# Will this change to a Trainium2 kernel pass its check?

The kernel runs 3 model parts in a row (gemma, jetmoe, whisper) on the 8 cores of one Trainium2 chip. It is written with Tile and Bass and kept as a source tree under src/, which a build step joins into one file. The check builds it, runs it in the instruction-level simulator with the race detector on, and compares the outputs with a reference. The source before the change passes.

## The change

~~~diff
--- a/src/gemma/finish.py
+++ b/src/gemma/finish.py
@@ -5,13 +5,10 @@
 from src.gemma.config import D
 NEXT_D, NEXT_EPS = 2048, 1e-5
 LEAD = 2
-PIECES = [(0, 0, SPLIT), (1, 0, SPLIT)]
+PIECES = [(0, 640), (640, SPLIT)]
 def open_gather(kit):
-    every, at = [], 0
-    for k, (_, lo, hi) in enumerate(PIECES):
-        n = hi - lo + (LEAD if k == 0 else 0)
-        every.append(kit.arena.tile("x3_all", [P, 4, n], BF16, at=at))
-        at += -(-n * 8 // 32) * 32
+    first = LEAD + PIECES[0][1]
+    every = [kit.arena.tile("x3_all", [P, 8, n], BF16, at=at) for n, at in ((first, 0), (SPLIT - PIECES[0][1], 16 * first))]
     kit.exchange.open(every)
     kit.keep(x3_all=every)
 def finish(kit):
@@ -31,14 +28,14 @@
     total = norms.pair_sum(nc, arena, kit.consts, 4, small[:, 5:6])
     norms.rstd(nc, kit.consts, small[:, 6:7], total[:], NEXT_D, NEXT_EPS)
     norms.split_float(nc, x3[:, 0:1], x3[:, 1:2], small[:, 6:7])
-    for k, (h, lo, hi) in enumerate(PIECES):
-        lead = LEAD if k == 0 else 0
-        send = x3[64 * h : 64 * h + 64, LEAD + lo - lead : LEAD + hi]
-        kit.exchange.gather(kit["x3_all"][k][:], send, "R (j p) f -> S (R p) j f", {"j": 4})
+    for k, (lo, hi) in enumerate(PIECES):
+        send = x3[:, LEAD + lo - (LEAD if k == 0 else 0) : LEAD + hi]
+        kit.exchange.gather(kit["x3_all"][k][:], send, "R (k p) f -> S (R p) k f", {"k": 8})
     kit.keep(x3=rows)
 def store(kit):
     out = kit.outs[0].rearrange("(j p) d -> p j d", p=P)
-    for (h, lo, hi), piece in zip(PIECES, kit["x3_all"]):
-        first = h * SPLIT + lo
-        kit.nc.sync.dma_start(out=out[:, :, first : first + hi - lo], in_=piece[:, :, lo - hi :])
+    for (lo, hi), piece in zip(PIECES, kit["x3_all"]):
+        for h in range(2):
+            first = h * SPLIT + lo
+            kit.nc.sync.dma_start(out=out[:, :, first : first + hi - lo], in_=piece[:, 4 * h : 4 * h + 4, lo - hi :])
 
--- a/src/jetmoe/combine.py
+++ b/src/jetmoe/combine.py
@@ -16,8 +16,13 @@
         for i, lo, width in parts_of(D, h):
             cols = slice(h * SPLIT + lo, h * SPLIT + lo + width)
             ps = kit.arena.bank(banks[(3 * h + i) % len(banks)], [P, width])
-            group(nc, ps[:], [(lhsT, rhs[:, cols]) for lhsT, rhs in pairs])
-            nc.vector.tensor_tensor(send[:, lo : lo + width], ps[:], extra[:, max(0, j - 1), cols], op=ALU.add)
+            products, more = [(lhsT, rhs[:, cols]) for lhsT, rhs in pairs], extra[:, max(0, j - 1), cols]
+            if j == 0:
+                group(nc, ps[:], products)
+                nc.vector.tensor_tensor(send[:, lo : lo + width], ps[:], more, op=ALU.add)
+            else:
+                group(nc, ps[:], [*products, (kit.consts.ident[:], more)])
+                nc.scalar.copy(out=send[:, lo : lo + width], in_=ps[:])
             if i == 2:
                 self.sums.send(j, h, send)
             yield
@@ -29,7 +34,7 @@
     def tail(self):
         for j in range(1, BLOCKS):
             for h in range(2):
-                yield from self.piece(j, h, (4, 5))
+                yield from self.piece(j, h, (5, 6))
         self.kit.stream.free("j_sd", "j_extra1")
     def fold(self, blocks, banks):
         return self.sums.fold([(j, h) for j in blocks for h in range(2)], banks)
--- a/src/jetmoe/finish.py
+++ b/src/jetmoe/finish.py
@@ -16,6 +16,7 @@
     for i, acc in enumerate(sums):
         cols = slice(i * STEP, (i + 1) * STEP)
         kit.nc.vector.tensor_tensor(x4[:, cols], acc[:], x4[:, cols], op=ALU.add)
+    gather_all(kit)
 def gather_all(kit):
     x4, every = kit["x4"], kit["x4_all"]
     for half in range(2):
--- a/src/jetmoe/gather.py
+++ b/src/jetmoe/gather.py
@@ -13,16 +13,19 @@
         self.hTe = self.kit.arena.tile("j_hTe", [P, DC, SLOTS], BF16)
         self.evac = Evacuate(self.kit.nc, "va")
         self.kit.keep(j_hTe=self.hTe)
-    def normalize(self, k, half, lo, hi):
-        nc, piece = self.kit.nc, self.kit["x3_all"][k]
+    def normalize(self, k, lo, hi):
+        nc, piece, blocks = self.kit.nc, self.kit["x3_all"][k], []
+        lead = piece.shape[2] - (hi - lo)
         if k == 0:
-            nc.vector.tensor_tensor(self.scale[:], piece[:, :, 0], piece[:, :, 1], op=ALU.add)
-        first, lead = half * SPLIT + lo, piece.shape[2] - (hi - lo)
-        n = min(hi - lo, D - first)
-        for j in range(4):
-            out, rows = self.h[:, j, first : first + n], piece[:, j, lead : lead + n]
-            nc.vector.tensor_scalar(out, rows, self.scale[:, j : j + 1], None, op0=ALU.mult)
-        return range(first // P, (first + n) // P)
+            nc.vector.tensor_tensor(self.scale[:], piece[:, :4, 0], piece[:, :4, 1], op=ALU.add)
+        for half in range(2):
+            first = half * SPLIT + lo
+            n = min(hi - lo, D - first)
+            for j in range(4):
+                out, rows = self.h[:, j, first : first + n], piece[:, 4 * half + j, lead : lead + n]
+                nc.vector.tensor_scalar(out, rows, self.scale[:, j : j + 1], None, op0=ALU.mult)
+            blocks += range(first // P, (first + n) // P)
+        return blocks
     def gather(self, c):
         kit, nc = self.kit, self.kit.nc
         ps = kit.arena.bank(c % 4, [P, SLOTS])
--- a/src/schedule.py
+++ b/src/schedule.py
@@ -100,9 +100,7 @@
     return combine
 def whisper(kit, combine):
     self_attn.attend(kit)
-    moe_finish.tail(kit, combine.fold([1, 2, 3], (5, 6, 7)))
     whisper_setup.open_cross(kit)
-    moe_finish.gather_all(kit)
-    cross_attn.attend(kit)
+    cross_attn.attend(kit, lambda: moe_finish.tail(kit, combine.fold([1, 2, 3], (5, 6, 7))))
     whisper_mlp.run(kit)
 
--- a/src/whisper/cross_attn.py
+++ b/src/whisper/cross_attn.py
@@ -3,12 +3,13 @@
 from src.whisper import rows
 from src.whisper.config import DC, E, HC, HEADS, N, SCALE, head
 MAX_AT, LOW_AT, ROW = HC + HEADS, HC + 2 * HEADS, HC + 3 * HEADS
-def attend(kit):
+def attend(kit, before_scores):
     nc, arena, stream = kit.nc, kit.arena, kit.stream
     hT = rows.normed_turned(kit, kit["w_x5"][:], "w_g_c", "w_b_c")
     kit.keep(w_xc=rows.plus_bias(kit, "w_xc", kit["w_x5"][:], "w_b_co"))
     qT = queries(kit, stream.take("w_cq"), hT)
     stream.free("w_cq")
+    before_scores()
     om = arena.tile("w_om", [N, ROW], BF16)
     high = om[:, MAX_AT : MAX_AT + HEADS]
     maxima(kit, qT, high)
--- a/src/whisper/rows.py
+++ b/src/whisper/rows.py
@@ -11,17 +11,19 @@
     return turned(kit, "w_hT", hn[:], kit[bias], kit[gain])
 def turned(kit, name, rows, bias, gain=None):
     nc, arena = kit.nc, kit.arena
-    flipped = arena.bank(0, [P, DC, N], BF16)
     columns = rows.rearrange("t (p c) -> t c p", c=DC)
-    for c in range(DC):
-        nc.tensor.transpose(flipped[:, c, :], columns[:, c, :], kit.consts.ident[:N, :N])
     out = arena.tile(name, [P, DC, N], BF16)
-    evac = Evacuate(nc, "va")
-    for c in range(DC):
-        if gain is None:
-            evac.shifted(out[:, c, :], flipped[:, c, :], bias[:, c : c + 1])
-        else:
-            evac.affine(out[:, c, :], flipped[:, c, :], gain[:, c : c + 1], bias[:, c : c + 1])
+    for engine, bank, first, last in (("a", 4, 0, 4), ("v", 0, 4, DC)):
+        flipped = arena.bank(bank, [P, last - first, N], BF16)
+        for c in range(first, last):
+            nc.tensor.transpose(flipped[:, c - first, :], columns[:, c, :], kit.consts.ident[:N, :N])
+        evac = Evacuate(nc, engine)
+        for c in range(first, last):
+            args = out[:, c, :], flipped[:, c - first, :]
+            if gain is None:
+                evac.shifted(*args, bias[:, c : c + 1])
+            else:
+                evac.affine(*args, gain[:, c : c + 1], bias[:, c : c + 1])
     return out
 def full_width(kit, pairs, first_bank):
     out = []
--- a/src/whisper/self_attn.py
+++ b/src/whisper/self_attn.py
@@ -5,9 +5,8 @@
 def project(kit):
     nc, arena, stream = kit.nc, kit.arena, kit.stream
     x = kit["w_x"][:N, :]
-    hT = rows.normed_turned(kit, x, "w_g_a", "w_b_a", fill=4)
+    hT = rows.normed_turned(kit, x, "w_g_a", "w_b_a", fill=2)
     kit.stream.resume(kit["w_stats_read"])
-    kit.keep(w_xa=rows.plus_bias(kit, "w_xa", x, "w_b_o"))
     qT = rows.heads(kit, "w_qT", stream.take("w_q"), hT, kit["w_b_q"], 1)
     kT = rows.heads(kit, "w_kT", stream.take("w_k"), hT, kit["w_b_k"], 2)
     v = arena.tile("w_v", [N, HC], BF16)
@@ -41,7 +40,7 @@
     nc, arena = kit.nc, kit.arena
     qT, kT, v = project(kit)
     p = softmax(kit, qT, kT)
-    kit.fill(5)
+    kit.fill(4)
     flipped = arena.bank(3, [P, HEADS, N], BF16)
     for i in range(HEADS):
         nc.tensor.transpose(flipped[:N, i, :], p[:, i, :], kit.consts.ident[:N, :N])
@@ -58,6 +57,7 @@
         Evacuate(nc, "v").shifted(send[:n, m, :], mix[:n, m, :], kit["w_b_v"][:n, m : m + 1])
     every, y_all = kit["w_mixT_all"], kit["w_y_all"]
     kit.exchange.gather(every[:], send[:].rearrange("p m t -> p (m t)"), "R p f -> S p R f")
+    kit.keep(w_xa=rows.plus_bias(kit, "w_xa", kit["w_x"][:N, :], "w_b_o"))
     kit.fill(6)
     mixT = every[:].rearrange("p r (m t) -> p r m t", m=3)
     w = kit.stream.take("w_o")
~~~

## Review

The question is in what order the phases run in src/schedule.py and where the arena, the exchange and the buffers handed between the parts are defined.

~~~text
$ cat -n src/schedule.py | sed -n '1,80p'
1	from src.common import consts
2	from src.common.arena import Arena
3	from src.common.consts import Consts
4	from src.common.exchange import Exchange
5	from src.common.kit import Kit
6	from src.common.stream import RING_BYTES, Stream
7	from src.common.types import AF, BF16, P
8	from src.common.vectors import Vectors
9	from src.gemma import finish, mlp, plan, post, qkv, setup
10	from src.gemma.attention import Attention
11	from src.jetmoe import experts, overflow, routing
12	from src.jetmoe import finish as moe_finish
13	from src.jetmoe import plan as moe_plan
14	from src.jetmoe.combine import Combine
15	from src.jetmoe.gather import Rows
16	from src.jetmoe.shared import Shared
17	from src.whisper import cross_attn, memory, self_attn
18	from src.whisper import mlp as whisper_mlp
19	from src.whisper import plan as whisper_plan
20	from src.whisper import setup as whisper_setup
21	STAGES = ["setup", *plan.STAGES, *moe_plan.STAGES, *whisper_plan.STAGES, "end"]
22	HANDOVER = [
23	    ("x3", (2 + 1152) * 2, "g_out", "j_out"),
24	    ("x3_all", 18496, "g_down", "j_shared"),
25	    ("x4_all", 4 * 2048 * 2, "w_cross", "w_cross"),
26	]
27	def all_buffers():
28	    return consts.BUFFERS + plan.BUFFERS + moe_plan.BUFFERS + whisper_plan.BUFFERS + HANDOVER
29	def all_loads(ins, extra):
30	    whisper = whisper_plan.loads(ins)
31	    moe, late = moe_plan.loads(ins, extra)
32	    return plan.loads(ins, whisper[:2]) + moe + whisper[2:5] + [late] + whisper[5:]
33	def run(tc, ctx, ins, outs):
34	    nc = tc.nc
35	    arena = Arena(tc, ctx, STAGES, all_buffers(), RING_BYTES)
36	    extra = nc.dram_tensor("extra", [P, 4, 2048], BF16)
37	    stream = Stream(tc, arena, all_loads(ins, extra))
38	    kit = Kit(tc, nc, ins, outs, arena, Consts(nc, arena), stream, Exchange(tc), Vectors(nc, arena))
39	    kit.keep(j_extra=extra)
40	    with tc.manual_schedule():
41	        gemma(kit)
42	        whisper(kit, jetmoe(kit))
43	        kit.exchange.close()
44	def gemma(kit):
45	    setup.load_x(kit)
46	    setup.first_loads(kit)
47	    kit.stream.fill()
48	    setup.load_own(kit)
49	    kit.consts.finish()
50	    setup.masks(kit)
51	    qkv.project(kit)
52	    kit.keep(w_banks=(4, 7))
53	    kit.filler = memory.steps(kit)
54	    whisper_setup.load_first(kit)
55	    kit.fill()
56	    setup.late_loads(kit)
57	    routing.load(kit)
58	    whisper_setup.early(kit)
59	    Attention(kit).run()
60	    post.after_attention(kit)
61	    kit.fill(3)
62	    routing.route(kit)
63	    whisper_setup.load(kit)
64	    kit.keep(g_gm2=kit.vectors.ready("g_gm2", 1.0))
65	    overflow.clear(kit)
66	    kit.keep(w_banks=(0, 1))
67	    mlp.up(kit)
68	    whisper_setup.constants(kit)
69	    mlp.down(kit)
70	    kit.tc.mark_branch_hint_location(overflow.LABEL)
71	    finish.finish(kit)
72	    kit.fill(99)
73	def jetmoe(kit):
74	    rows = Rows(kit)
75	    overflow.overflow(kit, rows, finish.PIECES)
76	    rows.start()
77	    side = Shared(kit, rows.h)
78	    for k, piece in enumerate(finish.PIECES):
79	        for c in rows.normalize(k, *piece):
80	            rows.gather(c)
~~~

schedule.py line 2 imports the arena from src/common/arena.py, and the x3_all buffer has 18496 bytes. The question of this read is how tiles and banks are placed by the arena.

~~~text
$ cat -n src/common/arena.py | sed -n '1,53p'
1	import random
2	from concourse import bass
3	from src.common.types import BF16, F32, P, size_of
4	SBUF_BYTES = 207 * 1024
5	BANK_BYTES = 2048
6	BANKS = 8
7	def place_in_order(buffers, start):
8	    placed, at, top = [], {}, start
9	    for name, size, first, last in buffers:
10	        size = -(-size // 32) * 32
11	        offset = start
12	        for lo, hi in sorted((o, o + s) for o, s, f, l in placed if f <= last and first <= l):
13	            if offset + size <= lo:
14	                break
15	            offset = max(offset, hi)
16	        placed.append((offset, size, first, last))
17	        at[name], top = (offset, size), max(top, offset + size)
18	    return at, top
19	def lay_out(buffers, start, limit):
20	    assert len({b[0] for b in buffers}) == len(buffers) and all(b[2] <= b[3] for b in buffers)
21	    chance, best = random.Random(1), None
22	    for turn in range(2000):
23	        spread = turn % 40 / 20
24	        order = sorted(buffers, key=lambda b: -b[1] * (b[3] - b[2] + 1) ** (turn % 3 / 4) * (1 + chance.random() * spread))
25	        at, top = place_in_order(order, start)
26	        if top <= limit:
27	            return at
28	        best = min(top, best or top)
29	    raise AssertionError(f"arena: the buffers do not fit ({best} > {limit})")
30	class Arena:
31	    def __init__(self, tc, ctx, stages, buffers, ring_bytes):
32	        index = {s: i for i, s in enumerate(stages)}
33	        self.ring_at = 0
34	        self.at = lay_out([(n, b, index[f], index[l]) for n, b, f, l in buffers], ring_bytes, SBUF_BYTES)
35	        self.pool = ctx.enter_context(tc.tile_pool(name="arena", bufs=1))
36	        self.psum = ctx.enter_context(tc.tile_pool(name="banks", bufs=1, space=bass.MemoryType.PSUM))
37	        self.made = 0
38	    def _tag(self, name):
39	        self.made += 1
40	        return f"{name}_{self.made}"
41	    def tile(self, name, shape, dtype, part=0, parts=1, at=0):
42	        offset, size = self.at[name]
43	        step = size // parts // 32 * 32
44	        assert at % 32 == 0 and at + size_of(shape, dtype) <= step, (name, shape, step)
45	        tag = self._tag(name)
46	        return self.pool.tile(list(shape), dtype, name=tag, tag=tag, offset=offset + part * step + at)
47	    def raw(self, name, offset, shape, dtype):
48	        tag = self._tag(name)
49	        return self.pool.tile(list(shape), dtype, name=tag, tag=tag, offset=offset)
50	    def bank(self, i, shape=(P, 512), dtype=F32, banks=1):
51	        assert size_of(shape, dtype) <= banks * BANK_BYTES and i + banks <= BANKS
52	        tag = self._tag(f"bank{i}")
53	        return self.psum.tile(list(shape), dtype, name=tag, tag=tag, offset=i * BANK_BYTES)
~~~

Tiles get a fixed offset in one pool with a fresh tag each, and banks likewise. The fold of blocks 1 to 3 uses banks 5, 6 and 7 in the diff. The question of this read is how combine.py makes its pieces and which banks its tail uses.

~~~text
$ cat -n src/jetmoe/combine.py | sed -n '1,35p'
1	from src.common.matmul import group
2	from src.common.reduce import BLOCKS, SPLIT, RowSums, parts_of
3	from src.common.types import ALU, P
4	from src.jetmoe.config import D, SB
5	class Combine:
6	    def __init__(self, kit):
7	        self.kit = kit
8	        self.sums = RowSums(kit, "j", D)
9	    def piece(self, j, h, banks):
10	        kit, nc = self.kit, self.kit.nc
11	        back, y, extra = kit["j_back"], kit["j_y"], kit.stream.take("j_extra0" if j == 0 else "j_extra1")
12	        hid, t = kit["j_hid_head" if j == 0 else "j_hid_tail"], slice(j * P, (j + 1) * P)
13	        own = t if j == 0 else slice((j - 1) * P, j * P)
14	        pairs = ((back[:, 0, t], y[:, 0]), (hid[:, 1, own], y[:, 1]), (hid[:SB, 0, own], kit.stream.take("j_sd")[:SB, 0]))
15	        send = self.sums.send_tile(j, h)
16	        for i, lo, width in parts_of(D, h):
17	            cols = slice(h * SPLIT + lo, h * SPLIT + lo + width)
18	            ps = kit.arena.bank(banks[(3 * h + i) % len(banks)], [P, width])
19	            group(nc, ps[:], [(lhsT, rhs[:, cols]) for lhsT, rhs in pairs])
20	            nc.vector.tensor_tensor(send[:, lo : lo + width], ps[:], extra[:, max(0, j - 1), cols], op=ALU.add)
21	            if i == 2:
22	                self.sums.send(j, h, send)
23	            yield
24	    def head(self):
25	        for h in range(2):
26	            for _ in self.piece(0, h, (0, 1, 2, 3)):
27	                pass
28	        self.kit.stream.free("j_extra0")
29	    def tail(self):
30	        for j in range(1, BLOCKS):
31	            for h in range(2):
32	                yield from self.piece(j, h, (4, 5))
33	        self.kit.stream.free("j_sd", "j_extra1")
34	    def fold(self, blocks, banks):
35	        return self.sums.fold([(j, h) for j in blocks for h in range(2)], banks)
~~~

combine.py imports RowSums from src/common/reduce.py and hands its fold to it. The question of this read is how src/common/reduce.py sends and folds, and which engine waits for the sums.

~~~text
$ cat -n src/common/reduce.py | sed -n '1,53p'
1	from src.common.types import BF16, CORES, F32, P
2	SPLIT, STEP = 1152, 384
3	BLOCKS = 4
4	def half_width(width, h):
5	    return min(SPLIT, width - h * SPLIT)
6	def parts_of(width, h):
7	    return [(i, i * STEP, min(STEP, half_width(width, h) - i * STEP)) for i in range(3)]
8	def buffers(layer, first, last, sends=3, columns=SPLIT):
9	    return [(f"{layer}_send", sends * columns * 2, first, last), (f"{layer}_recv", 2 * BLOCKS * SPLIT * 2, first, last)]
10	class RowSums:
11	    def __init__(self, kit, layer, width, sends=3):
12	        self.kit, self.layer, self.width, self.sends = kit, layer, width, sends
13	        self.recv = {}
14	        for j in range(BLOCKS):
15	            for h in range(2):
16	                part = kit.arena.tile(f"{layer}_recv", [P, half_width(width, h)], BF16, part=2 * j + h, parts=2 * BLOCKS)
17	                self.recv[j, h] = part
18	        self.acc = None
19	    def open(self, *others):
20	        self.kit.exchange.open([*self.recv.values(), *others], len(self.recv) + 2 * len(others))
21	    def send_tile(self, j, h):
22	        return self.kit.arena.tile(f"{self.layer}_send", [P, half_width(self.width, h)], BF16, part=(2 * j + h) % self.sends, parts=self.sends)
23	    def send(self, j, h, rows):
24	        self.kit.exchange.scatter(self.recv[j, h][:], rows[:], "R (S p) f -> S (R p) f")
25	    def fold(self, steps, banks, first=True, last=True):
26	        kit = self.kit
27	        if first:
28	            self.acc = [kit.arena.bank(b, [P, STEP], F32) for b in banks]
29	        for k, (j, h) in enumerate(steps):
30	            for i, lo, n in parts_of(self.width, h):
31	                lhsT, rhs = kit.consts.fold[:, h * BLOCKS + j, :], self.recv[j, h][:, lo : lo + n]
32	                self.last = kit.nc.tensor.matmul(self.acc[i][:, :n], lhsT, rhs, start=first and k == 0, stop=last and k == len(steps) - 1)
33	        return self.acc
34	class ColumnSums(RowSums):
35	    def __init__(self, kit, layer, width, sends=2):
36	        self.kit, self.layer, self.width, self.sends = kit, layer, width, sends
37	        self.recv = {}
38	        for i in range(3):
39	            for h in range(2):
40	                self.recv[h, i] = kit.arena.tile(f"{layer}_recv", [P, BLOCKS, STEP], BF16, part=2 * i + h, parts=6)
41	        self.acc = None
42	    def send_tile(self, h, i):
43	        return self.kit.arena.tile(f"{self.layer}_send", [P, BLOCKS, STEP], BF16, part=(2 * i + h) % self.sends, parts=self.sends)
44	    def send(self, h, i, rows):
45	        flat = (t[:].rearrange("p j c -> p (j c)") for t in (self.recv[h, i], rows))
46	        self.kit.exchange.scatter(*flat, "R (S p) f -> S (R p) f")
47	    def fold(self, h, i, bank):
48	        kit = self.kit
49	        if h == 0:
50	            self.acc = [*(self.acc or []), kit.arena.bank(bank, [P, STEP], F32)]
51	        for j in range(BLOCKS):
52	            lhsT, rhs = kit.consts.fold[:, h * BLOCKS + j, :], self.recv[h, i][:, j, :]
53	            kit.nc.tensor.matmul(self.acc[i][:], lhsT, rhs, start=(h, j) == (0, 0), stop=(h, j) == (1, BLOCKS - 1))
~~~

The diff changes the two gathers of x3 and moves the gather of x4. The question of this read is how src/common/exchange.py opens, gathers and closes, and which semaphores its transfers use.

~~~text
$ cat -n src/common/exchange.py | sed -n '1,25p'
1	from src.common.types import CORES
2	GROUPS = [list(range(CORES))]
3	class Exchange:
4	    def __init__(self, tc):
5	        self.tc, self.context, self.cc, self.used = tc, None, None, 0
6	    def open(self, outs, sems=None):
7	        self.close()
8	        sems = len(outs) if sems is None else sems
9	        self.context = self.tc.collective(replica_groups=GROUPS, shared_outs=[o[:] for o in outs], sems=sems)
10	        self.cc, self.used = self.context.__enter__(), 0
11	    def close(self):
12	        if self.context is not None:
13	            self.context.__exit__(None, None, None)
14	            self.context = None
15	    def _sem(self):
16	        self.used += 1
17	        return self.cc.sems[self.used - 1]
18	    def scatter(self, recv, send, pattern):
19	        sem = self._sem()
20	        inc = self.cc.remote_dma_broadcast_einops(recv, send, remote_sem=sem, rearrange=pattern, sizes={"S": CORES})
21	        self.cc.wait_inc(sem, inc, acquire=[recv])
22	    def gather(self, recv, send, pattern, sizes=None):
23	        sem = self._sem()
24	        inc = self.cc.remote_dma_broadcast_einops(recv, send, remote_sem=sem, repeat=pattern, sizes=sizes or {})
25	        self.cc.wait_inc(sem, inc, acquire=[recv])
~~~

A scatter or gather sends on a semaphore of its own and announces the arrivals with wait_inc, which acquires recv. combine.py line 32 puts the tail on banks 4 and 5 in the old source. The question of this read is which banks src/whisper/rows.py uses and where it runs the filler steps.

~~~text
$ cat -n src/whisper/rows.py | sed -n '1,55p'
1	from src.common import norms
2	from src.common.matmul import Evacuate, group
3	from src.common.types import ALU, BF16, F32, P
4	from src.whisper.config import D, DC, EPS, N, PIECES
5	def normed_turned(kit, x, gain, bias, fill=0):
6	    nc, arena = kit.nc, kit.arena
7	    hn = arena.tile("w_hn", [N, D], BF16)
8	    read = norms.layer_norm(nc, kit.consts, arena.tile("w_stats", [N, 26], F32), x, PIECES, hn[:], EPS)
9	    kit.keep(w_stats_read=read)
10	    kit.fill(fill)
11	    return turned(kit, "w_hT", hn[:], kit[bias], kit[gain])
12	def turned(kit, name, rows, bias, gain=None):
13	    nc, arena = kit.nc, kit.arena
14	    flipped = arena.bank(0, [P, DC, N], BF16)
15	    columns = rows.rearrange("t (p c) -> t c p", c=DC)
16	    for c in range(DC):
17	        nc.tensor.transpose(flipped[:, c, :], columns[:, c, :], kit.consts.ident[:N, :N])
18	    out = arena.tile(name, [P, DC, N], BF16)
19	    evac = Evacuate(nc, "va")
20	    for c in range(DC):
21	        if gain is None:
22	            evac.shifted(out[:, c, :], flipped[:, c, :], bias[:, c : c + 1])
23	        else:
24	            evac.affine(out[:, c, :], flipped[:, c, :], gain[:, c : c + 1], bias[:, c : c + 1])
25	    return out
26	def full_width(kit, pairs, first_bank):
27	    out = []
28	    for i, (lo, hi) in enumerate(PIECES):
29	        ps = kit.arena.bank(first_bank + i, [P, hi - lo])
30	        group(kit.nc, ps[:N, :], pairs(lo, hi))
31	        out.append(ps)
32	    return out
33	def slice_to_all(kit, every, pairs, part, bank):
34	    ps = kit.arena.bank(bank, [P, 160])
35	    group(kit.nc, ps[:N, :], pairs)
36	    y = kit.arena.tile("w_y", [N, 160], BF16, part=part, parts=2)
37	    kit.nc.vector.tensor_copy(out=y[:], in_=ps[:N, :])
38	    kit.exchange.gather(every[:], y[:], "R p f -> S p R f")
39	def add_rows(kit, name, y, other):
40	    out = kit.arena.tile(name, [N, D], F32)
41	    kit.nc.vector.tensor_tensor(out[:], y[:].rearrange("t r f -> t (r f)"), other[:], op=ALU.add)
42	    return out
43	def plus_bias(kit, name, x, bias):
44	    out = kit.arena.tile(name, [N, D], F32)
45	    kit.nc.vector.tensor_tensor(out[:], x, kit[bias][:], op=ALU.add)
46	    return out
47	def heads(kit, name, w, hT, bias, bank):
48	    nc, arena = kit.nc, kit.arena
49	    ps = arena.bank(bank, [P, 3, N])
50	    out = arena.tile(name, [P, 3, N], BF16)
51	    for m, n in enumerate((P, P, 64)):
52	        group(nc, ps[:n, m, :], [(w[:, c, m * P : m * P + n], hT[:, c, :]) for c in range(DC)])
53	    nc.vector.tensor_tensor(out[:, :2, :], ps[:, :2, :], bias[:, :2].unsqueeze(2).to_broadcast([P, 2, N]), op=ALU.add)
54	    nc.vector.tensor_scalar(out[:64, 2, :], ps[:64, 2, :], bias[:64, 2:3], None, op0=ALU.add)
55	    return out
~~~

The diff now calls open_cross before the fold. The question of this read is which buffers and semaphores src/whisper/setup.py opens.

~~~text
$ cat -n src/whisper/setup.py | sed -n '1,44p'
1	from src.common.types import ALU, BF16, CORES, F32, P
2	from src.whisper.config import D, DC, FC, HC, HEADS, N
3	from src.whisper.plan import COLUMNS, RAGGED, ROWS
4	def load(kit):
5	    v, ins = kit.vectors, kit.ins
6	    for n in RAGGED[1:]:
7	        v.blocks(f"w_{n}", ins[f"whisper_{n}"], 3, 64)
8	    for n in COLUMNS:
9	        v.columns(f"w_{n}", ins[f"whisper_{n}"], DC)
10	    v.blocks("w_b_up", ins["whisper_b_up"], FC)
11	def load_first(kit):
12	    kit.vectors.blocks(f"w_{RAGGED[0]}", kit.ins[f"whisper_{RAGGED[0]}"], 3, 64)
13	def early(kit):
14	    kit.keep(w_b_ck=kit.vectors.ready("w_b_ck"))
15	def constants(kit):
16	    kit.keep(**{f"w_{n}": kit.vectors.ready(f"w_{n}") for n in (*COLUMNS, *RAGGED[1:], "b_up")})
17	    mask = kit.arena.tile("w_mask", [N, N], F32)
18	    kit.nc.gpsimd.memset(mask[:], 0.0)
19	    kit.nc.gpsimd.affine_select(out=mask[:], in_=mask[:], compare_op=ALU.is_ge, fill=-1e9, base=0, pattern=[[-1, N]], channel_multiplier=1)
20	    kit.keep(w_mask=mask)
21	def bias_rows(kit):
22	    for n in ROWS:
23	        t = kit.arena.tile(f"w_{n}", [N, D], BF16)
24	        kit.nc.gpsimd.dma_start(out=t[:], in_=kit.ins[f"whisper_{n}"][:].partition_broadcast(N))
25	        kit.keep(**{f"w_{n}": t})
26	def self_buffers(kit):
27	    arena = kit.arena
28	    kit.keep(
29	        w_x=arena.tile("w_x", [P, D], BF16),
30	        w_mixT_all=arena.tile("w_mixT_all", [P, CORES, 3 * N], BF16),
31	        w_y_all=arena.tile("w_y_all", [N, CORES, 160], BF16),
32	    )
33	    return kit["w_x"], kit["w_mixT_all"], kit["w_y_all"]
34	def open_cross(kit):
35	    arena = kit.arena
36	    kit.keep(
37	        x4_all=arena.tile("x4_all", [P, 4, 2048], BF16),
38	        w_om_all=arena.tile("w_om_all", [N, CORES, 3 * HEADS + HC], BF16),
39	        w_y2_all=arena.tile("w_y2_all", [N, CORES, 160], BF16),
40	        w_yrecv=arena.tile("w_yrecv", [P, D], BF16),
41	        w_y3_all=arena.tile("w_y3_all", [P, D], BF16),
42	    )
43	    names = ("x4_all", "w_om_all", "w_y2_all", "w_yrecv", "w_y3_all")
44	    kit.exchange.open([kit[n] for n in names], len(names) + 1)
~~~

Buffers are placed by the stages at which they start and end, as arena.py line 12 shows. HANDOVER ends x3_all at stage j_shared and x3 at j_out. The question of this read is which stages src/jetmoe/plan.py gives j_send, j_recv, x4 and the hidden tiles.

~~~text
$ cat -n src/jetmoe/plan.py | sed -n '1,53p'
1	from src.common.reduce import SPLIT, buffers
2	from src.common.stream import Load, blocked
3	from src.jetmoe.config import D, DC, FC, SB, SLOTS, T
4	from src.jetmoe.overflow import BUFFERS as OVERFLOW
5	STAGES = ["j_over", "j_gather", "j_shared", "j_up", "j_down", "j_sum", "j_out"]
6	BUFFERS = [
7	    ("j_gates", 16, "g_up", "j_over"),
8	    ("j_place", 16, "g_up", "j_over"),
9	    ("j_total", 32, "g_up", "j_over"),
10	    ("j_gates_bf", 8, "setup", "g_up"),
11	    ("j_route", 32 * 4, "g_up", "g_up"),
12	    ("j_count", 64, "g_up", "g_up"),
13	    ("j_tri", 512, "g_up", "g_up"),
14	    ("j_iota", SLOTS * 4, "g_up", "g_up"),
15	    ("j_pick", 4 * SLOTS * 2, "g_up", "j_gather"),
16	    ("j_weigh", 4 * SLOTS * 2, "g_up", "g_up"),
17	    ("j_back", 2 * T * 2, "g_up", "w_self"),
18	    ("j_gm", DC * 4, "g_up", "j_shared"),
19	    ("j_gm_bf", DC * 2, "setup", "g_up"),
20	    ("j_scale", 16, "j_over", "j_gather"),
21	    ("j_h", 4 * D * 2, "j_over", "j_shared"),
22	    ("j_hTe", DC * SLOTS * 2, "j_gather", "j_up"),
23	    ("j_hT", DC * T * 2, "j_gather", "j_out"),
24	    ("j_act", 4 * 1024, "j_shared", "j_out"),
25	    ("j_hid_head", 2 * 128 * 2, "j_shared", "j_sum"),
26	    ("j_hid_tail", 2 * 384 * 2, "j_sum", "w_self"),
27	    ("j_hid", FC * SLOTS * 2, "j_up", "j_down"),
28	    ("j_yT", 2 * 3 * SLOTS * 2, "j_down", "j_down"),
29	    ("j_y", 2 * D * 2, "j_up", "w_self"),
30	    *buffers("j", "j_down", "w_self"),
31	    *OVERFLOW,
32	    *[(f"j_{n}2{i}", 4 * 512 * 2, "g_out", "j_up") for n in ("gate", "up") for i in range(2)],
33	    ("x4", SPLIT * 2, "j_out", "w_cross"),
34	]
35	COLUMN_GROUPS = ((0, 9), (9, 18), (18, 22))
36	HOME = ((2, 0), (2, 1))
37	DOWN = ((0, 12), (12, 22))
38	def loads(ins, extra):
39	    gate, up, down, sd = (ins[f"jetmoe_w_{n}"] for n in ("gate", "up", "down", "sd"))
40	    shared = lambda part: [blocked(f"j_{w}{i}{part}", ins[f"jetmoe_w_{w}"], 8 * i, 8) for i in range(2) for w in ("sg", "su")]
41	    out, ahead = shared("head"), []
42	    for g, (lo, hi) in enumerate(COLUMN_GROUPS):
43	        for i in range(4):
44	            for n, w in (("gate", gate), ("up", up)):
45	                at_home = (g, i) in HOME
46	                load = blocked(f"j_{n}{g}{i}", w[0], 4 * i, 4, (lo * 128, hi * 128), home=f"j_{n}{g}{i}" if at_home else None, after="gemma")
47	                (ahead if at_home else out).append(load)
48	    behind = [w.name for w in out].index("j_gate10")
49	    out[behind:behind] = ahead
50	    out += [blocked(f"j_down{i}", down[0], 2 * i, 2) for i in range(FC // 2)]
51	    out.append(Load("j_sd", sd[:SB, :].rearrange("(c p) n -> p c n", c=1), 1, D, rows=SB))
52	    out.append(Load("j_extra0", extra[:, :1, :], 1, D))
53	    return out + shared("tail"), Load("j_extra1", extra[:, 1:, :], 3, D)
~~~

reduce.py lines 16 to 17 make the j_recv tiles once, before open_cross makes its five tiles. The question of this grep is where the docs say what happens to an older tile when a newer one overlaps its bytes.

~~~text
$ grep -rnE 'overlap|released|stale|manual_schedule' docs
(library or docs, not printed)
~~~

The docs grep pointed to docs/trainium-docs/programming-models/02-tile.md line 48 on offset tiles. What wait does Tile add when a placed tile overlaps earlier ones?

~~~text
$ cat -n docs/trainium-docs/programming-models/02-tile.md | sed -n '34,72p'
(library or docs, not printed)
~~~

The Tile page says of SBUF and PSUM tiles placed with offset= that the first write of one is held back until all use of earlier-written tiles sharing its bytes is over, so a cycle looks possible here. exchange.py line 9 opens the collective with shared_outs. The question of this grep is where the library defines the collective context itself.

~~~text
$ grep -rnE 'take_collective_slots|def remote_dma_broadcast_einops|def _?shared_outs|replica_group_handshake\(|class .*CollectiveContext' lib/concourse
(library or docs, not printed)
~~~

The grep pointed to lib/concourse/tile.py line 603 for the context class. On which engine does the entry wait stand, and which instructions become dependencies of it through shared_outs?

~~~text
$ cat -n lib/concourse/tile.py | sed -n '603,682p'
(library or docs, not printed)
~~~

tile.py lines 605 to 606 put the ready signal on the Pool queue; if one of its shared outs lies on bytes of j_recv, it likely holds that queue until the fold on TensorE has read j_recv. Does layer_norm, which rows.py line 8 calls, reach a Pool operation before it writes w_hn?

~~~text
$ cat -n src/common/norms.py | sed -n '1,27p'
1	from src.common.types import AF, ALU, F32
2	def sum_squares(nc, engine, junk, x, out):
3	    if engine is nc.scalar:
4	        nc.scalar.activation(out=junk, in_=x, func=AF.Square, accum_out=out)
5	    else:
6	        nc.vector.tensor_tensor_reduce(out=junk, in0=x, in1=x, scale=1.0, scalar=0.0, op0=ALU.mult, op1=ALU.add, accum_out=out)
7	def rstd(nc, consts, out, total, count, eps):
8	    rows = out.shape[0]
9	    nc.vector.tensor_scalar(out, total, 1.0 / count, eps, op0=ALU.mult, op1=ALU.add)
10	    nc.gpsimd.tensor_tensor(out=out, in0=out, in1=consts.neghalf[:rows, :], op=ALU.pow)
11	def split_float(nc, high, low, x):
12	    nc.vector.tensor_copy(out=high, in_=x)
13	    nc.vector.tensor_tensor(low, x, high, op=ALU.subtract)
14	def layer_norm(nc, consts, stats, x, pieces, out, eps):
15	    rows = x.shape[0]
16	    for i, (lo, hi) in enumerate(pieces):
17	        read = nc.vector.bn_stats(out=stats[:, 6 * i : 6 * i + 6], in_=x[:, lo:hi])
18	    mean, var, scale = (stats[:, k : k + 1] for k in (18, 19, 20))
19	    nc.vector.bn_aggr(out=stats[:, 18:20], in_=stats[:, : 6 * len(pieces)])
20	    nc.vector.tensor_scalar(scale, var, eps, None, op0=ALU.add)
21	    nc.gpsimd.tensor_tensor(out=scale, in0=scale, in1=consts.neghalf[:rows, :], op=ALU.pow)
22	    nc.vector.tensor_scalar(out, x, mean, scale, op0=ALU.subtract, op1=ALU.mult)
23	    return read
24	def pair_sum(nc, arena, consts, bank, part):
25	    total = arena.bank(bank, [128, 1], F32)
26	    nc.tensor.matmul(total[:], consts.pair[:], part, start=True, stop=True)
27	    return total
~~~

norms.py line 21 shows layer_norm runs pow on Pool before line 22 writes w_hn. Pool order is closed by those lines, the byte overlap of j_recv with an exchange buffer stays open but likely. Does the changed kernel build and run?

## Verdict

1. The change folds blocks 1 to 3 of j_recv (reduce.py lines 31-32) after open_cross (setup.py lines 34-44) and after the layer norm, transposes and queries of cross attention. Before, schedule.py lines 103-104 folded first.
2. jetmoe/plan.py line 30 still ends j_recv at w_self, while x4_all starts at w_cross (schedule.py line 25), so arena.py line 12 lets them share bytes. By the Tile page, an SBUF or PSUM tile placed with offset= is first written only after all use of earlier-written tiles sharing its bytes is over.
3. The ready signal stands on Pool and lists the five buffers of open_cross, x4_all among them, as shared outs, so with an overlap it waits for the fold on TensorE. In manual order (schedule.py line 40), norms.py line 21 (pow on Pool) is behind it; norms.py line 22 needs that pow to write w_hn; the transposes in rows.py need w_hn; the fold stands behind them on TensorE. That is a cycle. The exact offsets were not computed, so the overlap is open, but likely: j_recv has 18432 bytes, x4_all 16384, placed first-fit.
4. x3_all: 16 x 642 = 10272 plus 16 x 512 = 8192 gives 18464, within 18496; semaphores stay two.
5. Banks: the tail on 5 and 6 leaves bank 4 to the turn.

Forecast: deadlock.

## The check

~~~text
tile_stack_gemma_jetmoe_whisper.py: 39 modules, 1807 lines
E   concourse.bass_interp.DeadlockException: Deadlock detected!
E   Tile x4_all_728_4999 (needed by I-5004, InstRemoteDMABroadcastHostgenTriggerAnt from src/common/exchange.py:10) is waiting for a slot of tag 'x4_all_728' (without tag= or offset=, a tile's tag is its name) of pool 'arena' (bufs=1); live tiles on the bytes of that tag's free slots: j_recv_610_4090, j_recv_611_4091, j_recv_612_4092, j_recv_613_4093, j_recv_614_4094, j_recv_615_4095.
E   If tiles on the same bytes must be live at the same time, give one of them other bytes, for example with offset= or a larger ring window.
Core 0 deadlocked waiting for tile slot x4_all_728_4999 (space=SB, bytes=2097152, tag=Some("x4_all_728_arena_95")) in I-5004
(cores stuck: [0]; every core's waits and its program are in check.log)
1 failed
~~~

## Finding the cause

The kernel did not build: x4_all waits for a slot whose bytes six live j_recv tiles hold, so the byte overlap left open before is confirmed. Does a lifetime of j_recv that reaches w_cross remove the cycle and still fit?

The message names x4_all, needed by an exchange instruction, waiting for bytes held by six live j_recv tiles. src/jetmoe/plan.py line 30 ends j_recv at w_self, and x4_all starts at w_cross, so arena.py line 12 may place them on the same bytes. The change moves the fold of blocks 1 to 3, which reads j_recv, from before open_cross into the before_scores callback of cross_attn.py, without moving that end. The ready signal of open_cross stands on Pool and waits for that fold. Behind it on Pool is the pow of norms.py line 21, which norms.py line 22 needs for w_hn; the transposes on TensorE need w_hn, and the fold stands behind them on TensorE. In manual order none of these can pass another on the same engine, so the wait never ends.

~~~diff
--- a/src/jetmoe/plan.py
+++ b/src/jetmoe/plan.py
@@ -27,7 +27,7 @@
     ("j_hid", FC * SLOTS * 2, "j_up", "j_down"),
     ("j_yT", 2 * 3 * SLOTS * 2, "j_down", "j_down"),
     ("j_y", 2 * D * 2, "j_up", "w_self"),
-    *buffers("j", "j_down", "w_self"),
+    *buffers("j", "j_down", "w_cross"),
     *OVERFLOW,
     *[(f"j_{n}2{i}", 4 * 512 * 2, "g_out", "j_up") for n in ("gate", "up") for i in range(2)],
     ("x4", SPLIT * 2, "j_out", "w_cross"),
~~~

The arena likely still fits, since w_cross holds less than the busiest stages. With j_recv on bytes of its own through w_cross, the ready signal no longer waits for the fold, the build should end without a cycle, and the check likely passes.

~~~text
tile_stack_gemma_jetmoe_whisper.py: 39 modules, 1807 lines
Relative error of output 0 in the simulator: 6.087e-03
Relative error of output 1 in the simulator: 7.199e-03
Relative error of output 2 in the simulator: 8.683e-03
1 passed
~~~

## Why

The change moves the fold of blocks 1 to 3, which reads j_recv, from before open_cross in src/schedule.py into the before_scores callback of src/whisper/cross_attn.py, while src/jetmoe/plan.py still ended j_recv at w_self and x4_all starts at w_cross. The build stopped with x4_all waiting for bytes held by six live j_recv tiles. Ending j_send and j_recv at w_cross, with the fold left in the callback, gave a pass. The path that closes the cycle, likely through the Pool pow in src/common/norms.py line 21, w_hn and the transposes ahead of the fold on TensorE, was not isolated by the runs. In these runs, the build failed with this fold after open_cross and j_recv planned only to w_self; it held with the fold before open_cross, or with j_recv planned to w_cross.

Read before the verdict: src/schedule.py:1-80, src/common/arena.py:1-53, src/jetmoe/combine.py:1-35, src/common/reduce.py:1-53, src/common/exchange.py:1-25, src/whisper/rows.py:1-55, src/whisper/setup.py:1-44, src/jetmoe/plan.py:1-53, docs/trainium-docs/programming-models/02-tile.md:34-72, lib/concourse/tile.py:603-682, src/common/norms.py:1-27.
